# Will this change to a Trainium2 kernel pass its check?

The kernel runs 3 model parts in a row (gemma1b, dsv2, olmo1) on the 8 cores of one Trainium2 chip. It is written with Tile and Bass and kept as a source tree under src/, which a build step joins into one file. The check builds it, runs it in the instruction-level simulator with the race detector on, and compares the outputs with a reference. The source before the change passes.

## The change

~~~diff
--- a/src/dsv2/layer.py
+++ b/src/dsv2/layer.py
@@ -17,14 +17,14 @@
         freed[k] = s.dve.up(nc.vector.scalar_tensor_tensor(w[:, k, :], w[:, k, :], g(k), term, ALU.mult, ALU.add))
     else:
         freed[k] = s.dve.up(nc.vector.tensor_scalar(w[:, k, :], w[:, k, :], g(k), None, ALU.mult))
-def folding(env, m, w, tiles):
+def fold_kv(env, m, tiles):
     freed = {}
-    return (w, m.wtmp, env.c.gain), lambda s, i: [fold(env.nc, s, m, env.c, w, k, freed) for k in tiles(i)]
-def fold_q(env, m, tiles):
-    nc = env.nc
-    uses, work = folding(env, m, m.wq, lambda i: tiles)
-    with env.lanes.section("dsv2.fold_q", list(uses)) as s:
-        work(s, 0)
+    return (m.wkv, m.wtmp, env.c.gain), lambda s, i: [fold(env.nc, s, m, env.c, m.wkv, k, freed) for k in tiles(i)]
+def fold_q(env, m):
+    nc, freed = env.nc, {}
+    with env.lanes.section("dsv2.fold_q", [m.wq, m.wtmp, env.c.gain]) as s:
+        for k in range(G):
+            fold(nc, s, m, env.c, m.wq, k, freed)
     with env.lanes.section("dsv2.pack", [m.wq, m.wqr]) as s:
         q = m.wq[:, :G, :].rearrange("p k (h e) -> p k h e", h=2)[:, :, :, 128:192]
         s.pool.up(nc.gpsimd.tensor_copy(m.wqr[:].rearrange("p k (h e) -> p k h e", h=2), q))
--- a/src/gemma1b/config.py
+++ b/src/gemma1b/config.py
@@ -3,6 +3,7 @@
 OWN = 48
 SPLIT = 5
 FIRST = 32
+EARLY = 4
 LATE = 7
 HIDDEN = 864
 HIDDEN_TILES = [(m * 128, min(128, HIDDEN - m * 128)) for m in range(7)]
--- a/src/gemma1b/ffn.py
+++ b/src/gemma1b/ffn.py
@@ -29,10 +29,10 @@
         s.release(m.hall0, m.hall1, m.gate, m.up0, m.up1, m.act, *b[:3])
         out = ffn.in_halves(SPLIT, m.parta0, m.parta1)
         _lower(nc, s, m, b[3:7], range(TILES), m.hida, out, ready, 8 * FIRST, (SPLIT, m.parta0, m.parta1), lambda i: other[1](s, i))
-def lift_piece(env, m, first, last, banks=(0, 1, 2), other=((), None)):
+def lift_piece(env, m, first, last, banks=(0, 1, 2)):
     nc, lanes, b = env.nc, env.lanes, [env.banks[i] for i in banks]
-    with lanes.section("gemma.lift", [m.hallc, m.gate, m.up0, m.up1, m.act, m.hidb, *b[: min(3, last - first)], *other[0]]) as s:
-        _lift(nc, s, m, b[0:3], TILES_ROWS[first:last], m.hidb, lambda k: m.hallc[:, :, k, :], 8 * (OWN - FIRST), between=other[1] and (lambda i: other[1](s, i)))
+    with lanes.section("gemma.lift", [m.hallc, m.gate, m.up0, m.up1, m.act, m.hidb, *b[: min(3, last - first)]]) as s:
+        _lift(nc, s, m, b[0:3], TILES_ROWS[first:last], m.hidb, lambda k: m.hallc[:, :, k, :], 8 * (OWN - FIRST))
 def lower_piece(env, m, first, last):
     nc, lanes, b = env.nc, env.lanes, env.banks
     with lanes.section("gemma.lower", [m.hidb, (m.down0, m.down1)[first // SPLIT], (m.down0, m.down1)[(last - 1) // SPLIT], m.partb, *b[3 : 3 + min(3, last - first)]]) as s:
--- a/src/gemma1b/keys.py
+++ b/src/gemma1b/keys.py
@@ -1,17 +1,18 @@
 from src.common import norms
 from src.common.consts import ALU, gain
 from src.gemma1b import entry, heads
-from src.gemma1b.config import OWN, TILES
+from src.gemma1b.config import EARLY, OWN, TILES
 def run(env, m, t):
     nc, lanes, c, b = env.nc, env.lanes, env.c, env.banks
-    uses = [m.xgo, m.sq, m.wk, m.wv, m.kprod, m.kraw, m.ksq, m.krs, m.rs, m.kvo, c.ones, c.gain, c.eps, c.cs1, *b[:4], b[7]]
+    uses = [m.xgo, m.sq, m.wk0, m.wk1, m.wv, m.kprod, m.kraw, m.ksq, m.krs, m.rs, m.kvo, c.ones, c.gain, c.eps, c.cs1, *b[:4], b[7]]
     with lanes.section("gemma.keys", uses + entry.query_uses(env, m, t)) as s:
         pe, act, dve = s.pe, s.act, s.dve
         s.warm()
         ready = []
         for bank, part in ((b[1], 0), (b[3], 1)):
             for k in range(TILES):
-                last = nc.tensor.matmul(bank[:, :OWN], m.wk[:, k, 128 * part : 128 * part + 128], m.xgo[:, k, :], start=k == 0, stop=k == TILES - 1)
+                w = m.wk0[:, k, :] if k < EARLY else m.wk1[:, k - EARLY, :]
+                last = nc.tensor.matmul(bank[:, :OWN], w[:, 128 * part : 128 * part + 128], m.xgo[:, k, :], start=k == 0, stop=k == TILES - 1)
             ready.append(pe.up(last))
         counts, raws = heads.leave(nc, s, m.ksq, m.kraw, b[1][:, :OWN], b[3][:, :OWN], gain(c, "gemma1b_g_kn"), ready)
         of_x = pe.up(norms.total(nc, c.ones, b[7][:, :OWN], lambda k: m.sq[:, k, :], TILES))
--- a/src/gemma1b/layer.py
+++ b/src/gemma1b/layer.py
@@ -1,9 +1,10 @@
-from src.gemma1b.config import HIDDEN_TILES, LATE, SPLIT, WIDTH
+from src.gemma1b.config import EARLY, HIDDEN_TILES, LATE, SPLIT, WIDTH
 def rows(env, name):
     return env.ins["gemma1b_" + name].rearrange("(k p) n -> p k n", p=128)
 def attention_loads(env, m):
     runs = lambda name: env.ins["gemma1b_" + name].rearrange("(p k) n -> p k n", k=9)
-    return (m.wk, runs("w_k")), (m.wq, runs("w_q")), (m.wv, runs("w_v")), (m.wo, rows(env, "w_o"))
+    k = runs("w_k")
+    return (m.wk0, k[:, :EARLY, :]), (m.wk1, k[:, EARLY:, :]), (m.wq, runs("w_q")), (m.wv, runs("w_v")), (m.wo, rows(env, "w_o"))
 def lift_loads(env, m):
     up = rows(env, "w_up")
     return (m.gate, rows(env, "w_gate")), (m.up0, up[:, :LATE, :]), (m.up1, up[:, LATE:, :])
--- a/src/gemma1b/plan.py
+++ b/src/gemma1b/plan.py
@@ -1,6 +1,7 @@
 from src.common.arena import BF16, CONST, F32, WEIGHT as W, WORK as A
 TABLE = {
-    "wk": (W, [128, 9, 256], BF16),
+    "wk0": (W, [128, 4, 256], BF16),
+    "wk1": (W + 2048, [128, 5, 256], BF16),
     "wv": (W + 4608, [128, 9, 256], BF16),
     "wq": (W + 9216, [128, 9, 256], BF16),
     "wo": (W + 13824, [128, 2, 1152], BF16),
--- a/src/schedule.py
+++ b/src/schedule.py
@@ -49,10 +49,10 @@
         tail(env, g, d, o, outs)
 def gemma_attention(env, g, d, t):
     nc, tc, stream = env.nc, env.tc, env.stream
-    wk, wq, wv, wo = g_layer.attention_loads(env, g)
+    wk0, wk1, wq, wv, wo = g_layer.attention_loads(env, g)
     nc.scalar.preload_act_table_set(LOG_EXP)
     pid = nc.sync.partition_id()
-    for loads in (setup.first_gains(env.ins, t), [wk]):
+    for loads in ([wk0], setup.first_gains(env.ins, t), [wk1]):
         stream.batch(*loads, queue=nc.scalar)
     rows = g_entry.own_rows(env.ins, g, pid), g_entry.query_rows(env.ins, g, pid)
     stream.run(([rows[0]], setup.own_angles(env.ins, t, pid), [rows[1]], [wv], [wq], setup.query_angles(env.ins, env.c, t, pid)))
@@ -93,7 +93,7 @@
     stream.run((down0, [more["w_kv"]], down1, [more["w_q"]], [more["w_lift"]]))
     d_ffn.prepare(env, d.gate0, d.gate1, d.up0)
     d_keys.prepare(env, d)
-    g_ffn.first(env, g, d_layer.folding(env, d, d.wkv, lambda i: [i] if i < 5 else range(5, 9) if i == 8 else []))
+    g_ffn.first(env, g, d_layer.fold_kv(env, d, lambda i: [i] if i < 5 else range(5, 9) if i == 8 else []))
 def dsv2_attention(env, d, g, o):
     nc, tc, stream = env.nc, env.tc, env.stream
     lifts = d_layer.lift_loads(env, d)
@@ -105,7 +105,7 @@
         more = d_layer.attention_loads(env, d)
         stream.batch(lifts[0])
         d_layer.pack_kv(env, d)
-        g_ffn.lift_piece(env, g, 0, 4, other=d_layer.folding(env, d, d.wq, lambda i: [i]))
+        g_ffn.lift_piece(env, g, 0, 4)
         nc.scalar.preload_act_table_set(LOG_EXP)
         g_fold.run(env, g, False, d.y0a)
         r.gather(2, d.y0a[:, :FOLDED, :])
@@ -115,12 +115,12 @@
         stream.sent(env.lanes, [g.pause])
         stream.gate()
         stream.run((more["w_o"], *([load] for load in lifts[1:3])))
-        d_layer.fold_q(env, d, range(4, 9))
+        d_layer.fold_q(env, d)
         nc.scalar.preload_act_table_set(GELU)
         g_ffn.lift_piece(env, g, 4, 7, banks=(3, 4, 0))
         d_ffn.prepare(env, d.up1)
         d_ffn.prepare_lower(env, d)
-        stream.batch(lifts[3])
+        stream.run(([lifts[3]], d_layer.lower_loads(env, d)[0]))
         nc.scalar.preload_act_table_set(LOG_EXP)
         d_queries.squares(env, d)
         d_queries.products(env, d, 0)
@@ -139,10 +139,10 @@
         r.scatter(1, d.part0[:])
         d_mix.products(env, d, 1)
         r.scatter(2, d.part1[:])
-        g_ffn.lower_piece(env, g, 0, 3)
+        g_ffn.lower_piece(env, g, 0, 4)
         d_attn_out.run(env, d, False)
         r.gather(3, d.h2a[:])
-        g_ffn.lower_piece(env, g, 3, 9)
+        g_ffn.lower_piece(env, g, 4, 9)
         r.scatter(6, g.partb[:])
         d_attn_out.run(env, d, True)
         r.gather(4, d.h2b0[:])
@@ -153,7 +153,7 @@
 def dsv2_ffn(env, d, g, o):
     stream = env.stream
     stream.gate()
-    stream.run(d_layer.lower_loads(env, d))
+    stream.batch(*d_layer.lower_loads(env, d)[1])
     more = o_layer.loads(env, o)
     stream.run((more["k"][:2], more["k"][2:]))
     env.nc.scalar.preload_act_table_set(LOG_EXP)
~~~

## Review

The change moves loads, splits wk, and moves dsv2 folding work between sections. Which order do the streams, gates, sections and gathers in src/schedule.py have before the change?

~~~text
$ cat -n src/schedule.py | sed -n '1,80p'
1	import src.dsv2.attn_out as d_attn_out
2	import src.dsv2.ffn as d_ffn
3	import src.dsv2.fold as d_fold
4	import src.dsv2.keys as d_keys
5	import src.dsv2.latent as d_latent
6	import src.dsv2.layer as d_layer
7	import src.dsv2.mix as d_mix
8	import src.dsv2.output as d_output
9	import src.dsv2.plan as d_plan
10	import src.dsv2.queries as d_queries
11	import src.dsv2.scores as d_scores
12	import src.gemma1b.attn_out as g_attn_out
13	import src.gemma1b.entry as g_entry
14	import src.gemma1b.ffn as g_ffn
15	import src.gemma1b.fold as g_fold
16	import src.gemma1b.keys as g_keys
17	import src.gemma1b.layer as g_layer
18	import src.gemma1b.mix as g_mix
19	import src.gemma1b.output as g_output
20	import src.gemma1b.plan as g_plan
21	import src.gemma1b.queries as g_queries
22	import src.gemma1b.scores as g_scores
23	import src.olmo1.cache as o_cache
24	import src.olmo1.entry as o_entry
25	import src.olmo1.layer as o_layer
26	import src.olmo1.mix as o_mix
27	import src.olmo1.output as o_output
28	import src.olmo1.plan as o_plan
29	import src.olmo1.scores as o_scores
30	import src.olmo1.token as o_token
31	from src.common import setup
32	from src.common.consts import GELU, LOG_EXP, SILU
33	from src.common.env import Env
34	from src.common.exchange import Round, on_rank0
35	from src.dsv2.config import FOLDED, OWN, SPLIT
36	def run(tc, ins, outs, stack):
37	    nc = tc.nc
38	    env = Env(tc, ins, stack)
39	    g = env.arena.lay("gemma", g_plan.TABLE)
40	    d = env.arena.lay("dsv2", d_plan.TABLE)
41	    o = env.arena.lay("olmo", o_plan.TABLE)
42	    t = setup.place(nc, env.arena)
43	    with tc.manual_schedule():
44	        gemma_attention(env, g, d, t)
45	        gemma_ffn(env, g, d)
46	        dsv2_attention(env, d, g, o)
47	        dsv2_out(env, d, g, o)
48	        dsv2_ffn(env, d, g, o)
49	        tail(env, g, d, o, outs)
50	def gemma_attention(env, g, d, t):
51	    nc, tc, stream = env.nc, env.tc, env.stream
52	    wk, wq, wv, wo = g_layer.attention_loads(env, g)
53	    nc.scalar.preload_act_table_set(LOG_EXP)
54	    pid = nc.sync.partition_id()
55	    for loads in (setup.first_gains(env.ins, t), [wk]):
56	        stream.batch(*loads, queue=nc.scalar)
57	    rows = g_entry.own_rows(env.ins, g, pid), g_entry.query_rows(env.ins, g, pid)
58	    stream.run(([rows[0]], setup.own_angles(env.ins, t, pid), [rows[1]], [wv], [wq], setup.query_angles(env.ins, env.c, t, pid)))
59	    setup.identity(nc, env.lanes, env.c, t)
60	    with Round(tc, [g.kvall[:], g.ysums0[:], g.ysums1[:], g.hall0[:], g.hall1[:], g.hallc[:]]) as r:
61	        g_entry.own(env, g, t)
62	        setup.fill_gains(nc, env.lanes, env.arena, env.c, t)
63	        setup.fill_own(nc, env.lanes, env.arena, env.c, t)
64	        g_keys.run(env, g, t)
65	        r.gather(0, g.kvo[:])
66	        stream.sent(env.lanes)
67	        stream.gate()
68	        lifts = g_layer.lift_loads(env, g)
69	        stream.run(([wo], [lifts[0]]))
70	        setup.fill_queries(nc, env.lanes, env.arena, env.c, t)
71	        setup.mask(nc, env.lanes, env.c, t)
72	        g_queries.run(env, g)
73	        g_scores.run(env, g)
74	        g_entry.residual(env, g)
75	        setup.load_rest(nc, env.ins, env.c, t)
76	        g_mix.run(env, g)
77	        r.scatter(1, g.yhead0[:])
78	        r.scatter(2, g.yhead1[:])
79	        stream.sent(env.lanes)
80	        stream.gate()
~~~

The start of src/schedule.py shows wk issued on the scalar queue by stream.batch with the gains first, then stream.run for the others. What follows in gemma_ffn, dsv2_attention, dsv2_out and dsv2_ffn, in particular the order of gates, batches and lower pieces?

~~~text
$ cat -n src/schedule.py | sed -n '80,159p'
80	        stream.gate()
81	        stream.run(([lifts[1]], [lifts[2]]))
82	        g_attn_out.run(env, g)
83	        r.gather(3, g.h20[:])
84	        r.gather(4, g.h21[:])
85	        r.gather(5, g.h2c[:])
86	        stream.sent(env.lanes, [g.pause, g.pause, g.pause])
87	        setup.fill_rest(nc, env.lanes, env.arena, env.c, t)
88	def gemma_ffn(env, g, d):
89	    stream = env.stream
90	    stream.gate()
91	    down0, down1 = g_layer.lower_loads(env, g)
92	    more = d_layer.attention_loads(env, d)
93	    stream.run((down0, [more["w_kv"]], down1, [more["w_q"]], [more["w_lift"]]))
94	    d_ffn.prepare(env, d.gate0, d.gate1, d.up0)
95	    d_keys.prepare(env, d)
96	    g_ffn.first(env, g, d_layer.folding(env, d, d.wkv, lambda i: [i] if i < 5 else range(5, 9) if i == 8 else []))
97	def dsv2_attention(env, d, g, o):
98	    nc, tc, stream = env.nc, env.tc, env.stream
99	    lifts = d_layer.lift_loads(env, d)
100	    with Round(tc, [g.sumsa0[:], g.sumsa1[:], d.yall0[:], d.yall1[:], d.latall[:]]) as r:
101	        r.scatter(0, g.parta0[:])
102	        r.scatter(1, g.parta1[:])
103	        stream.sent(env.lanes)
104	        stream.gate()
105	        more = d_layer.attention_loads(env, d)
106	        stream.batch(lifts[0])
107	        d_layer.pack_kv(env, d)
108	        g_ffn.lift_piece(env, g, 0, 4, other=d_layer.folding(env, d, d.wq, lambda i: [i]))
109	        nc.scalar.preload_act_table_set(LOG_EXP)
110	        g_fold.run(env, g, False, d.y0a)
111	        r.gather(2, d.y0a[:, :FOLDED, :])
112	        r.gather(3, d.y0a[:, FOLDED:, :])
113	        d_latent.run(env, d)
114	        r.gather(4, d.lat[:])
115	        stream.sent(env.lanes, [g.pause])
116	        stream.gate()
117	        stream.run((more["w_o"], *([load] for load in lifts[1:3])))
118	        d_layer.fold_q(env, d, range(4, 9))
119	        nc.scalar.preload_act_table_set(GELU)
120	        g_ffn.lift_piece(env, g, 4, 7, banks=(3, 4, 0))
121	        d_ffn.prepare(env, d.up1)
122	        d_ffn.prepare_lower(env, d)
123	        stream.batch(lifts[3])
124	        nc.scalar.preload_act_table_set(LOG_EXP)
125	        d_queries.squares(env, d)
126	        d_queries.products(env, d, 0)
127	        d_keys.rotary(env, d)
128	        d_queries.products(env, d, 1)
129	        d_queries.turn(env, d)
130	        d_keys.run(env, d)
131	    env.nc.gpsimd.tensor_copy(env.c.y0t[:, :, :OWN], d.y0a[:])
132	    d_scores.run(env, d)
133	def dsv2_out(env, d, g, o):
134	    stream = env.stream
135	    with Round(env.tc, [d.sumsx[:], d.sums0[:], d.sums1[:], d.hall2a[:], d.hall2b0[:], d.hall2b1[:], g.sumsb[:]]) as r:
136	        d_mix.start(env, d)
137	        r.scatter(0, d.partx[:])
138	        d_mix.products(env, d, 0)
139	        r.scatter(1, d.part0[:])
140	        d_mix.products(env, d, 1)
141	        r.scatter(2, d.part1[:])
142	        g_ffn.lower_piece(env, g, 0, 3)
143	        d_attn_out.run(env, d, False)
144	        r.gather(3, d.h2a[:])
145	        g_ffn.lower_piece(env, g, 3, 9)
146	        r.scatter(6, g.partb[:])
147	        d_attn_out.run(env, d, True)
148	        r.gather(4, d.h2b0[:])
149	        r.gather(5, d.h2b1[:])
150	        stream.sent(env.lanes, [g.pause, g.pause, g.pause])
151	        env.nc.scalar.preload_act_table_set(SILU)
152	        d_ffn.lift(env, d)
153	def dsv2_ffn(env, d, g, o):
154	    stream = env.stream
155	    stream.gate()
156	    stream.run(d_layer.lower_loads(env, d))
157	    more = o_layer.loads(env, o)
158	    stream.run((more["k"][:2], more["k"][2:]))
159	    env.nc.scalar.preload_act_table_set(LOG_EXP)
~~~

The start of src/schedule.py shows the order of the first loads and gathers up to the gate at line 80. Which files of src hold a definition of a class or function, so that stream and lanes can be found?

~~~text
$ grep -rnE '^class |def (batch|run|gate|sent|section|release|take|lay|gather|scatter|up|between)\b' src
src/olmo1/mix.py:4:def run(env, m):
src/olmo1/cache.py:4:def run(env, m, chunk):
src/olmo1/token.py:3:def run(env, m):
src/gemma1b/mix.py:4:def run(env, m):
src/gemma1b/queries.py:4:def run(env, m):
src/gemma1b/fold.py:4:def run(env, m, second, out):
src/gemma1b/scores.py:4:def run(env, m):
src/gemma1b/attn_out.py:4:def run(env, m):
src/gemma1b/keys.py:5:def run(env, m, t):
src/schedule.py:36:def run(tc, ins, outs, stack):
src/common/arena.py:5:class Arena:
src/common/arena.py:12:    def lay(self, prefix, table):
src/common/stream.py:1:class Stream:
src/common/stream.py:7:    def sent(self, lanes, pause=()):
src/common/stream.py:15:    def gate(self):
src/common/stream.py:17:    def batch(self, *loads, queue=None):
src/common/stream.py:29:    def run(self, batches):
src/common/order.py:2:class Line:
src/common/order.py:5:    def up(self, ins):
src/common/order.py:9:class Section:
src/common/order.py:22:    def release(self, *tensors):
src/common/order.py:35:class Lanes:
src/common/order.py:40:    def section(self, name, uses):
src/common/env.py:5:class Env:
src/common/exchange.py:4:class Round:
src/common/exchange.py:16:    def gather(self, i, mine, pattern="R p n t -> S p R n t"):
src/common/exchange.py:18:    def scatter(self, i, mine, pattern="R p S n t -> S p R n t"):
src/dsv2/latent.py:5:def run(env, m):
src/dsv2/scores.py:3:def run(env, m):
src/dsv2/attn_out.py:5:def run(env, m, second):
src/dsv2/keys.py:21:def run(env, m):
src/build.py:43:class Module:
~~~

The second half of src/schedule.py shows lower_loads in dsv2_ffn after a gate, and lifts[3] batched at line 123; the grep put Stream in src/common/stream.py. How does Stream order batches, gates, sent and its queue argument?

~~~text
$ cat -n src/common/stream.py | sed -n '1,60p'
1	class Stream:
2	    DEPTH = 8
3	    def __init__(self, tc):
4	        self.tc, self.turn = tc, 0
5	        self.sems = [tc.alloc_semaphore(f"stream{i}") for i in range(self.DEPTH)]
6	        self.left, self.ticks, self.need = tc.alloc_semaphore("left"), 0, 0
7	    def sent(self, lanes, pause=()):
8	        with lanes.section("sent", list(pause[:1])) as s:
9	            s.pool.up(self.tc.nc.gpsimd.nop())
10	            for t in pause:
11	                self.tc.nc.gpsimd.wait_ge(s.pool.sem, s.pool.n)
12	                s.pool.up(self.tc.nc.gpsimd.memset(t[:], 0.0))
13	            self.tc.nc.gpsimd.nop().then_inc(self.left, 1)
14	        self.ticks += 1
15	    def gate(self):
16	        self.need = self.ticks
17	    def batch(self, *loads, queue=None):
18	        queue = queue or self.tc.nc.sync
19	        sem = self.sems[self.turn % self.DEPTH]
20	        loads = list(loads)
21	        tensors = list({id(load[0]): load[0] for load in loads}.values())
22	        with self.tc.tile_critical(name=f"load{self.turn}", done={(sem, 16 * len(loads)): [t[:] for t in tensors]}):
23	            if self.need:
24	                queue.wait_ge(self.left, self.need)
25	                self.need = 0
26	            for tensor, source, *dst in loads:
27	                queue.dma_start(dst[0] if dst else tensor[:], source).then_inc(sem, 16)
28	        self.turn += 1
29	    def run(self, batches):
30	        for loads in batches:
31	            self.batch(*loads)
32	def pieces(tensor, source, cuts, dst=None):
33	    dst = tensor[:] if dst is None else dst
34	    edges = [0, *cuts, source.shape[1]]
35	    return [(tensor, source[:, a:z, :], dst[:, a:z, :]) for a, z in zip(edges, edges[1:])]
~~~

The grep put Line, Section and Lanes in src/common/order.py. How does a section order the engines, how does release act, and are the uses it lists what protects a tile?

~~~text
$ cat -n src/common/order.py | sed -n '1,70p'
1	ENGINES = ("pe", "act", "dve", "pool")
2	class Line:
3	    def __init__(self, sem):
4	        self.sem, self.n = sem, 0
5	    def up(self, ins):
6	        ins.then_inc(self.sem, 1)
7	        self.n += 1
8	        return self.n
9	class Section:
10	    def __init__(self, tc, name, sems, uses):
11	        self.tc, self.name, self.uses, self.done = tc, name, list(uses), {}
12	        self.lines = {e: Line(sems[e]) for e in ENGINES}
13	        self.early = set()
14	    def __enter__(self):
15	        self.pe, self.act, self.dve, self.pool = (self.lines[e] for e in ENGINES)
16	        self.ctx = self.tc.tile_critical(name=self.name, done=self.done)
17	        self.ctx.__enter__()
18	        return self
19	    def free(self, line, count, *tensors):
20	        self.done.setdefault((line.sem, count), []).extend(t[:] for t in tensors)
21	        self.early |= {id(t) for t in tensors}
22	    def release(self, *tensors):
23	        for line in self.lines.values():
24	            if line.n:
25	                self.free(line, line.n, *tensors)
26	    def warm(self):
27	        self.pool.up(self.tc.nc.gpsimd.nop())
28	    def __exit__(self, *exc):
29	        if exc[0] is None:
30	            last = [t[:] for t in self.uses if id(t) not in self.early]
31	            for line in self.lines.values():
32	                if line.n:
33	                    self.done.setdefault((line.sem, line.n), []).extend(last)
34	        return self.ctx.__exit__(*exc)
35	class Lanes:
36	    RING = 4
37	    def __init__(self, tc):
38	        self.tc, self.turn = tc, 0
39	        self.sets = [{e: tc.alloc_semaphore(f"lane_{e}{i}") for e in ENGINES} for i in range(self.RING)]
40	    def section(self, name, uses):
41	        sems = self.sets[self.turn % self.RING]
42	        self.turn += 1
43	        return Section(self.tc, name, sems, uses)
~~~

The change shows gemma tiles at W and above. Which tiles does src/dsv2/plan.py place where, including wq, wkv, wtmp, up1, down tiles and wqr?

~~~text
$ cat -n src/dsv2/plan.py | sed -n '1,80p'
1	from src.common.arena import BF16, CONST, F32, WEIGHT as W, WORK as A
2	TABLE = {
3	    "wkv": (W + 69312, [128, 16, 576], BF16),
4	    "wq": (W + 87744, [128, 16, 384], BF16),
5	    "wqr": (W + 100032, [128, 9, 128], BF16),
6	    "lift": (W + 104128, [128, 4, 512], BF16),
7	    "wo": (W + 108224, [128, 2, 2048], BF16),
8	    "gate0": (W + 116480, [128, 5568], BF16),
9	    "gate1": (W + 127616, [128, 5568], BF16),
10	    "up0": (W, [128, 5568], BF16),
11	    "up1": (W + 11136, [128, 5568], BF16),
12	    "down0": (W + 22272, [128, 6, 1024], BF16),
13	    "down1": (W + 34560, [128, 6, 1024], BF16),
14	    "wkr": (A + 25152, [128, 9, 128], BF16),
15	    "wtmp": (A + 39712, [128, 2, 576], F32),
16	    "y0a": (CONST + 5536, [128, 9, 32], BF16),
17	    "yall0": (W + 138752, [128, 8, 5, 32], BF16),
18	    "yall1": (W + 141312, [128, 8, 4, 32], BF16),
19	    "sqall": (W + 143360, [128, 9, 256], BF16),
20	    "rsq": (A + 53952, [128, 2], F32),
21	    "xga": (A + 13280, [128, 16, 6], F32),
22	    "xgb": (A + 13664, [128, 16, 26], F32),
23	    "sq": (A + 15328, [128, 9, 32], BF16),
24	    "sqa": (A + 15328, [128, 16, 6], BF16),
25	    "sqb": (A + 15520, [128, 16, 26], BF16),
26	    "lv": (A + 13280, [128, 4, 256], BF16),
27	    "rs": (A + 17376, [128, 32], F32),
28	    "lat": (A + 17504, [128, 5, 32], BF16),
29	    "latg": (A + 17824, [128, 4, 32], F32),
30	    "lsq": (A + 18336, [128, 4, 32], BF16),
31	    "lrs": (A + 18592, [128, 32], F32),
32	    "mixa": (A + 18720, [128, 2, 48], BF16),
33	    "mixb": (A + 18912, [128, 2, 208], BF16),
34	    "latall": (A + 29920, [128, 8, 5, 32], BF16),
35	    "q": (A + 32480, [128, 3, 256], BF16),
36	    "kn": (A + 34016, [128, 2, 256], BF16),
37	    "kr": (A + 16352, [128, 2, 256], BF16),
38	    "v": (A + 36064, [128, 2, 256], BF16),
39	    "t": (A + 47008, [128, 2, 256], F32),
40	    "kt": (A + 20736, [128, 2, 256], F32),
41	    "sm": (W + 146944, [128, 4, 256], F32),
42	    "st": (A + 53888, [128, 16], F32),
43	    "p": (W + 138752, [128, 4, 256], BF16),
44	    "inv": (W + 140800, [128, 2, 256], F32),
45	    "pt": (W + 144896, [128, 2, 2, 256], BF16),
46	    "partx": (A + 37088, [128, 8, 16, 6], BF16),
47	    "part0": (A + 38624, [128, 8, 8, 26], BF16),
48	    "part1": (A + 41952, [128, 8, 8, 26], BF16),
49	    "sumsx": (A + 22848, [128, 8, 16, 6], BF16),
50	    "sums0": (A + 24384, [128, 8, 8, 26], BF16),
51	    "sums1": (A + 27712, [128, 8, 8, 26], BF16),
52	    "x1": (A + 32480, [128, 16, 32], F32),
53	    "h2a": (A + 16352, [128, 16, 6], BF16),
54	    "h2b0": (A + 16544, [128, 8, 26], BF16),
55	    "h2b1": (A + 16960, [128, 8, 26], BF16),
56	    "hall2a": (A + 3328, [128, 8, 16, 6], BF16),
57	    "hall2b0": (A + 4864, [128, 8, 8, 26], BF16),
58	    "hall2b1": (A + 8192, [128, 8, 8, 26], BF16),
59	    "ha": (A + 17504, [128, 16, 48], BF16),
60	    "hb0": (A + 37088, [128, 8, 208], BF16),
61	    "hb1": (A + 40416, [128, 8, 208], BF16),
62	    "act": (A + 34560, [128, 3, 208], F32),
63	    "hida": (A + 19744, [128, 6, 48], BF16),
64	    "hidb": (A, [128, 6, 208], BF16),
65	    "parta": (A + 23232, [128, 8, 16, 6], BF16),
66	    "sumsa": (A + 24768, [128, 8, 16, 6], BF16),
67	    "partb0": (A + 37920, [128, 8, 8, 26], BF16),
68	    "partb1": (A + 41248, [128, 8, 8, 26], BF16),
69	    "sumsb0": (A + 44576, [128, 8, 8, 26], BF16),
70	    "sumsb1": (A + 47904, [128, 8, 8, 26], BF16),
71	    "y1t": (A + 51232, [128, 16, 32], BF16),
72	    "nat0": (A + 23232, [128, 1024], BF16),
73	    "nat1": (A + 20736, [128, 1024], BF16),
74	}
~~~

The change to src/gemma1b/plan.py splits wk at W into wk0 and wk1 at W + 2048. Where do the other gemma tiles lie, and do the halves fill the same bytes as before?

~~~text
$ cat -n src/gemma1b/plan.py | sed -n '1,80p'
1	from src.common.arena import BF16, CONST, F32, WEIGHT as W, WORK as A
2	TABLE = {
3	    "wk": (W, [128, 9, 256], BF16),
4	    "wv": (W + 4608, [128, 9, 256], BF16),
5	    "wq": (W + 9216, [128, 9, 256], BF16),
6	    "wo": (W + 13824, [128, 2, 1152], BF16),
7	    "gate": (W + 22080, [128, 9, 864], BF16),
8	    "up0": (W + 37632, [128, 7, 864], BF16),
9	    "up1": (W + 49728, [128, 2, 864], BF16),
10	    "down0": (W + 53184, [128, 7, 640], BF16),
11	    "down1": (W + 62144, [128, 7, 512], BF16),
12	    "xo": (A, [128, 1152], BF16),
13	    "xt": (A + 2304, [128, 9, 48], F32),
14	    "sq": (A + 4032, [128, 9, 48], BF16),
15	    "xg": (A + 4896, [128, 9, 48], F32),
16	    "rs": (A + 49600, [128, 48], F32),
17	    "kprod": (A + 6624, [128, 4, 48], F32),
18	    "ksq": (A + 7392, [128, 2, 48], BF16),
19	    "krs": (A + 7584, [128, 48], F32),
20	    "kvo": (A + 7776, [128, 4, 48], BF16),
21	    "kvall": (A + 8160, [128, 8, 4, 48], BF16),
22	    "xgo": (A + 11232, [128, 9, 48], BF16),
23	    "xq": (W + 69312, [128, 2, 1152], BF16),
24	    "sqq": (W + 73920, [128, 9, 192], BF16),
25	    "xgq": (A + 20544, [128, 9, 192], BF16),
26	    "vt": (A + 47008, [128, 2, 384], BF16),
27	    "v": (A + 43168, [128, 3, 256], BF16),
28	    "qprod": (A + 15168, [128, 4, 192], F32),
29	    "qsq": (A + 18240, [128, 2, 192], BF16),
30	    "rq": (A + 19008, [128, 2], F32),
31	    "rs2": (A + 19072, [128, 48], F32),
32	    "pause": (W + 79744, [128, 1024], BF16),
33	    "qt": (A + 19776, [128, 2, 192], BF16),
34	    "sm": (A + 20544, [128, 2, 384], F32),
35	    "p": (A + 23616, [128, 2, 384], BF16),
36	    "inv": (A + 25152, [128, 192], F32),
37	    "qraw": (A + 25920, [128, 2, 192], F32),
38	    "kraw": (A + 27456, [128, 2, 48], F32),
39	    "pt": (A + 28224, [128, 3, 192], BF16),
40	    "st": (A + 29376, [128, 16], F32),
41	    "mix": (A + 29440, [128, 2, 192], BF16),
42	    "yhead0": (A + 15168, [128, 8, 5, 24], BF16),
43	    "yhead1": (A + 17088, [128, 8, 4, 24], BF16),
44	    "ysums0": (A + 49792, [128, 8, 5, 24], BF16),
45	    "ysums1": (A + 51712, [128, 8, 4, 24], BF16),
46	    "t": (A + 30208, [128, 9, 48], F32),
47	    "h20": (A + 31936, [128, 5, 32], BF16),
48	    "h21": (A + 32256, [128, 4, 32], BF16),
49	    "h2c": (A + 32512, [128, 9, 16], BF16),
50	    "x1": (A + 45280, [128, 9, 32], F32),
51	    "x1b": (CONST + 1920, [128, 9, 16], F32),
52	    "hall0": (A + 32800, [128, 8, 5, 32], BF16),
53	    "hall1": (A + 35360, [128, 8, 4, 32], BF16),
54	    "hallc": (A + 37408, [128, 8, 9, 16], BF16),
55	    "act": (A, [128, 3, 256], F32),
56	    "hida": (A + 3072, [128, 7, 256], BF16),
57	    "hidb": (A + 52096, [128, 7, 128], BF16),
58	    "parta0": (A + 6912, [128, 8, 5, 32], BF16),
59	    "parta1": (A + 9472, [128, 8, 4, 32], BF16),
60	    "partb": (A, [128, 8, 9, 16], BF16),
61	    "sumsa0": (A + 20544, [128, 8, 5, 32], BF16),
62	    "sumsa1": (A + 23104, [128, 8, 4, 32], BF16),
63	    "sumsb": (A + 49792, [128, 8, 9, 16], BF16),
64	    "fold": (A + 11520, [128, 9, 32], F32),
65	    "fsq": (A + 12672, [128, 9, 32], BF16),
66	    "nat": (A + 20736, [128, 1152], BF16),
67	}
~~~

The change to src/dsv2/layer.py replaces folding by fold_kv and makes fold_q run all G tiles. What does fold write and wait on, and which tiles do lift_loads and lower_loads name?

~~~text
$ cat -n src/dsv2/layer.py | sed -n '1,70p'
1	from src.common.consts import ACT, ALU, gain
2	from src.common.stream import pieces
3	from src.dsv2.config import GEMMA_TILES as G, TILES
4	def rows(env, name):
5	    return env.ins["dsv2_" + name].rearrange("(k p) n -> p k n", p=128)
6	def attention_loads(env, m):
7	    loads = {name: (w, rows(env, name)) for w, name in ((m.wkv, "w_kv"), (m.wq, "w_q"), (m.lift, "w_lift"))}
8	    loads["w_o"] = pieces(m.wo, rows(env, "w_o"), (1,))
9	    return loads
10	def fold(nc, s, m, c, w, k, freed):
11	    g = lambda k: gain(c, "dsv2_g_a")[:, k : k + 1]
12	    if k + G < TILES:
13	        term = m.wtmp[:, k % 2, : w.shape[2]]
14	        if k - 2 in freed:
15	            nc.scalar.wait_ge(s.dve.sem, freed[k - 2])
16	        nc.vector.wait_ge(s.act.sem, s.act.up(nc.scalar.activation(term, w[:, k + G, :], ACT.Copy, scale=g(k + G))))
17	        freed[k] = s.dve.up(nc.vector.scalar_tensor_tensor(w[:, k, :], w[:, k, :], g(k), term, ALU.mult, ALU.add))
18	    else:
19	        freed[k] = s.dve.up(nc.vector.tensor_scalar(w[:, k, :], w[:, k, :], g(k), None, ALU.mult))
20	def folding(env, m, w, tiles):
21	    freed = {}
22	    return (w, m.wtmp, env.c.gain), lambda s, i: [fold(env.nc, s, m, env.c, w, k, freed) for k in tiles(i)]
23	def fold_q(env, m, tiles):
24	    nc = env.nc
25	    uses, work = folding(env, m, m.wq, lambda i: tiles)
26	    with env.lanes.section("dsv2.fold_q", list(uses)) as s:
27	        work(s, 0)
28	    with env.lanes.section("dsv2.pack", [m.wq, m.wqr]) as s:
29	        q = m.wq[:, :G, :].rearrange("p k (h e) -> p k h e", h=2)[:, :, :, 128:192]
30	        s.pool.up(nc.gpsimd.tensor_copy(m.wqr[:].rearrange("p k (h e) -> p k h e", h=2), q))
31	def pack_kv(env, m):
32	    with env.lanes.section("dsv2.pack", [m.wkv, m.wkr]) as s:
33	        kv = m.wkv[:, :G, 512:576].unsqueeze(2).to_broadcast([128, G, 2, 64])
34	        s.pool.up(env.nc.gpsimd.tensor_copy(m.wkr[:].rearrange("p k (r e) -> p k r e", r=2), kv))
35	def lift_loads(env, m):
36	    out = []
37	    for name, tensors in (("w_gate", (m.gate0, m.gate1)), ("w_up", (m.up0, m.up1))):
38	        for i, t in enumerate(tensors):
39	            out.append((t, rows(env, name)[:, 8 * i : 8 * i + 8, :], t[:, : 8 * 684].rearrange("p (k n) -> p k n", k=8)))
40	    return out
41	def lower_loads(env, m):
42	    out = []
43	    for i, t in enumerate((m.down0, m.down1)):
44	        down = env.ins["dsv2_w_down"][:, 1024 * i : 1024 * i + 1024]
45	        out.append([(t, down[:640, :].rearrange("(k p) n -> p k n", p=128), t[:, :5, :]), (t, down[640:, :], t[:44, 5, :])])
46	    return out
~~~

Stream, Section, both plans and src/dsv2/layer.py were printed: dsv2 down0 at W + 22272 lies in gemma gate, W + 22080 to W + 37632, so the early down0 load could overwrite it, the wq folding moves wholly into fold_q, and stream semaphores shift in a ring of 8. The change touches lift_piece in src/gemma1b/ffn.py, and the schedule calls the unchanged lower_piece for 0 to 4 and 4 to 9 instead of 0 to 3 and 3 to 9. Which banks do _lift and _lower use?

~~~text
$ cat -n src/gemma1b/ffn.py | sed -n '1,70p'
1	from src.common import ffn
2	from src.common.consts import ACT
3	from src.gemma1b.config import FIRST, HIDDEN_TILES, LATE, OWN, SPLIT, TILES
4	TILES_ROWS = [(i, rows) for i, (_, rows) in enumerate(HIDDEN_TILES)]
5	AT = [at for at, _ in HIDDEN_TILES]
6	ROWS = [rows for _, rows in HIDDEN_TILES]
7	def _lift(nc, s, m, banks, tiles, hid, moving, columns, split=0, between=None):
8	    return ffn.lift(
9	        nc, s, banks, tiles, TILES,
10	        lambda i, k: m.gate[:, k, AT[i] : AT[i] + ROWS[i]],
11	        lambda i, k: m.up0[:, k, AT[i] : AT[i] + ROWS[i]] if k < LATE else m.up1[:, k - LATE, AT[i] : AT[i] + ROWS[i]],
12	        moving,
13	        ACT.Gelu_apprx_tanh, lambda i: m.act[:, i, :], lambda i: hid[: ROWS[i], i, :], columns, split, between=between,
14	    )
15	def _lower(nc, s, m, banks, outs, hid, out, ready, columns, halves=None, between=None):
16	    down = lambda n, k: m.down0[: ROWS[k], k, 128 * n : 128 * n + 128] if n < SPLIT else m.down1[: ROWS[k], k, 128 * (n - SPLIT) : 128 * (n - SPLIT) + 128]
17	    ffn.lower(
18	        nc, s, banks, outs, len(ROWS), down,
19	        lambda k: hid[: ROWS[k], k, :], ready,
20	        out, columns, lambda bank: bank.rearrange("p (c t) -> p c t", c=8), halves, between,
21	    )
22	def first(env, m, other):
23	    nc, b = env.nc, env.banks
24	    uses = [m.hall0, m.hall1, m.gate, m.up0, m.up1, m.down0, m.down1, m.act, m.hida, m.parta0, m.parta1, *b[:7], *other[0]]
25	    with env.lanes.section("gemma.ffn", uses) as s:
26	        s.warm()
27	        moving = lambda k: m.hall0[:, :, k, :] if k < SPLIT else m.hall1[:, :, k - SPLIT, :]
28	        ready = _lift(nc, s, m, b[0:6], TILES_ROWS, m.hida, moving, 8 * FIRST, SPLIT)
29	        s.release(m.hall0, m.hall1, m.gate, m.up0, m.up1, m.act, *b[:3])
30	        out = ffn.in_halves(SPLIT, m.parta0, m.parta1)
31	        _lower(nc, s, m, b[3:7], range(TILES), m.hida, out, ready, 8 * FIRST, (SPLIT, m.parta0, m.parta1), lambda i: other[1](s, i))
32	def lift_piece(env, m, first, last, banks=(0, 1, 2), other=((), None)):
33	    nc, lanes, b = env.nc, env.lanes, [env.banks[i] for i in banks]
34	    with lanes.section("gemma.lift", [m.hallc, m.gate, m.up0, m.up1, m.act, m.hidb, *b[: min(3, last - first)], *other[0]]) as s:
35	        _lift(nc, s, m, b[0:3], TILES_ROWS[first:last], m.hidb, lambda k: m.hallc[:, :, k, :], 8 * (OWN - FIRST), between=other[1] and (lambda i: other[1](s, i)))
36	def lower_piece(env, m, first, last):
37	    nc, lanes, b = env.nc, env.lanes, env.banks
38	    with lanes.section("gemma.lower", [m.hidb, (m.down0, m.down1)[first // SPLIT], (m.down0, m.down1)[(last - 1) // SPLIT], m.partb, *b[3 : 3 + min(3, last - first)]]) as s:
39	        _lower(nc, s, m, b[3:6], range(first, last), m.hidb, lambda n: m.partb[:, :, n, :], (), 8 * (OWN - FIRST))
~~~

src/schedule.py calls prepare, prepare_lower and lift of src/dsv2/ffn.py around the moved down0 load. Which tiles and rows do these write and read, on which engines?

~~~text
$ cat -n src/dsv2/ffn.py | sed -n '1,75p'
1	from src.common import ffn
2	from src.common.consts import ACT, ALU
3	from src.dsv2.config import FIRST, HIDDEN_ROWS, OWN, SPLIT, TILES
4	TILES_ROWS = list(enumerate(HIDDEN_ROWS))
5	def prepare(env, *tensors):
6	    for t in tensors:
7	        env.nc.gpsimd.memset(t[:, 8 * 684 :], 0.0)
8	def prepare_lower(env, m):
9	    for t in (m.down0, m.down1):
10	        env.nc.gpsimd.memset(t[:, 5, :], 0.0)
11	def _lift(nc, s, m, banks, tiles, hid, moving, columns, split):
12	    return ffn.lift(
13	        nc, s, banks, tiles, TILES,
14	        *(lambda i, k, w=w: w[k // 8][:, 684 * (k % 8) + 128 * i : 684 * (k % 8) + 128 * i + 128] for w in ((m.gate0, m.gate1), (m.up0, m.up1))),
15	        moving,
16	        ACT.Silu, lambda i: m.act[:, i, :], lambda i: hid[: HIDDEN_ROWS[i], i, :], columns, split,
17	    )
18	def _lower(nc, s, m, banks, outs, hid, out, ready, columns, beside=None, halves=None):
19	    ffn.lower(
20	        nc, s, banks, outs, 6,
21	        lambda n, k: (m.down0, m.down1)[n // SPLIT][:, k, 128 * (n % SPLIT) : 128 * (n % SPLIT) + 128],
22	        lambda k: hid[:, k, :], ready,
23	        out, columns, lambda bank: bank.rearrange("p (c t) -> p c t", c=8), halves, beside=beside,
24	    )
25	def lift(env, m):
26	    nc, b = env.nc, env.banks
27	    n, last_rows = 8 * FIRST, HIDDEN_ROWS[-1]
28	    with env.lanes.section("dsv2.lift", [m.ha, m.gate0, m.gate1, m.up0, m.up1, m.act, m.hida, *b[:7]]) as s:
29	        pe, act, dve = s.pe, s.act, s.dve
30	        clear = dve.up(nc.vector.memset(m.hida[:, 5, :], 0.0))
31	        tiles = range(len(HIDDEN_ROWS))
32	        def products(into, i, halves, w):
33	            for k in range(8 * halves.start, 8 * halves.stop):
34	                stationary = w[k // 8][:, 684 * (k % 8) + 128 * i : 684 * (k % 8) + 128 * i + 128]
35	                last = nc.tensor.matmul(into, stationary, m.ha[:, k, :], start=k == 0, stop=k == TILES - 1)
36	            return last
37	        for i in tiles:
38	            last = products(b[0][:, n * i : n * i + n], i, slice(0, 2), (m.gate0, m.gate1))
39	        gates = pe.up(last)
40	        for i in tiles:
41	            products(b[1 + i][:, :n], i, slice(0, 1), (m.up0, m.up1))
42	        ups = [pe.up(products(b[1 + i][:, :n], i, slice(1, 2), (m.up0, m.up1))) for i in tiles]
43	        nc.scalar.wait_ge(pe.sem, gates)
44	        lit = m.act[:].rearrange("p a b -> p (a b)")
45	        nc.scalar.activation(lit[:, : 5 * n], b[0][:, : 5 * n], ACT.Silu)
46	        done = act.up(nc.scalar.activation(lit[:last_rows, 5 * n : 6 * n], b[0][:last_rows, 5 * n : 6 * n], ACT.Silu))
47	        nc.vector.wait_ge(act.sem, done)
48	        nc.vector.wait_ge(dve.sem, clear)
49	        for i in tiles:
50	            rows = HIDDEN_ROWS[i]
51	            nc.vector.wait_ge(pe.sem, ups[i])
52	            dve.up(nc.vector.tensor_tensor(m.hida[:rows, i, :], lit[:rows, n * i : n * i + n], b[1 + i][:rows, :n], ALU.mult))
53	def lower(env, m):
54	    nc, b = env.nc, env.banks
55	    with env.lanes.section("dsv2.lower", [m.hida, m.down0, m.down1, m.parta, *b[:4]]) as s:
56	        _lower(nc, s, m, b[:4], range(TILES), m.hida, lambda n: m.parta[:, :, n, :], (), 8 * FIRST)
57	def pack(nc, s, m):
58	    return s.dve.up(nc.vector.tensor_copy(m.ha[:].rearrange("p n (c t) -> p c n t", c=8), m.hall2a[:]))
59	def pack_more(env, m):
60	    for hall, out in ((m.hall2b0, m.hb0), (m.hall2b1, m.hb1)):
61	        with env.lanes.section("dsv2.pack_more", [hall, out]) as s:
62	            s.dve.up(env.nc.vector.tensor_copy(out[:].rearrange("p n (c t) -> p c n t", c=8), hall[:]))
63	def lift_piece(env, m, first, last, split=0):
64	    nc, banks = env.nc, env.banks[:6] if split else env.banks[5 : 5 + min(3, last - first)]
65	    with env.lanes.section("dsv2.lift", [m.hb0, m.hb1, m.gate0, m.gate1, m.up0, m.up1, m.act, m.hidb, *banks]) as s:
66	        if last == len(HIDDEN_ROWS):
67	            nc.vector.wait_ge(s.dve.sem, s.dve.up(nc.vector.memset(m.hidb[:, 5, :], 0.0)))
68	        _lift(nc, s, m, banks, TILES_ROWS[first:last], m.hidb, lambda k: (m.hb0, m.hb1)[k // SPLIT][:, k % SPLIT, :], 8 * (OWN - FIRST), split)
69	def lower_piece(env, m, first, last, beside=((), lambda s: None)):
70	    nc, b = env.nc, env.banks
71	    parts, downs = (m.partb0, m.partb1), (m.down0, m.down1)
72	    halves = range(first // SPLIT, (last - 1) // SPLIT + 1)
73	    with env.lanes.section("dsv2.lower", [m.hidb, *(t[h] for t in (downs, parts) for h in halves), *b[5 : 5 + min(3, last - first)], *beside[0]]) as s:
74	        _lower(nc, s, m, b[5:8], range(first, last), m.hidb, lambda n: parts[n // SPLIT][:, :, n % SPLIT, :], (), 8 * (OWN - FIRST), beside[1](s), (SPLIT, *parts) if len(halves) > 1 else None)
~~~

src/common/order.py and src/common/stream.py lean on tile_critical with done semaphores, and no line of them clears a semaphore. The Stream ring has 8 semaphores and the Lanes ring has 4 sets of one semaphore per engine, and the change puts each stream batch behind the first ones one turn later. Which pages of docs speak of done counts, semaphore reuse or clearing in a critical section?

~~~text
$ grep -rnE 'done=|tile_critical' docs
(library or docs, not printed)
~~~

The grep pointed to docs/trainium-docs/programming-models/02-tile.md, lines 118 to 160, for the rules of critical sections with done counts. How are done counts counted, and may two pending sections share a semaphore?

~~~text
$ cat -n docs/trainium-docs/programming-models/02-tile.md | sed -n '116,175p'
(library or docs, not printed)
~~~

Lines 147 to 161 of the tile page say that done counts start at section entry and that, on a semaphore listed in done=, an increment is held back until the count of the section before is complete; line 174 excepts increments from other cores.

## Verdict

1. The change splits wk, reorders first loads, moves folding of dsv2 wq k 0 to 3 into fold_q, loads dsv2 down0 at line 123, and regroups lower pieces.
2. wk0 takes 4*256*2 = 2048 bytes, so wk1 at W + 2048 ends at W + 4608, where wv starts. keys.py lists both.
3. Heaviest risk: dsv2 down0 (W + 22272 to W + 34560) lies in gemma gate (W + 22080 to W + 37632). The line 155 gate stood ahead before. Now lift_piece(4, 7) at line 120 and prepare_lower's memset at line 122 precede the load in the trace. In the printed plans, gemma gate is the one other tile that shares bytes with down0.
4. fold_q: ACT reads wq rows 9 to 15, DVE writes rows 0 to 8; ACT waits freed[k - 2] before reusing a wtmp half, DVE waits for ACT. Queries follow fold_q.
5. Stream ring: batch 8 now repeats sems[0] after wk0. By 02-tile.md, an increment of a semaphore listed in done=, unless it comes from another core, is held back until the count of the section before is complete. The earlier loads on a ring semaphore are traced ahead, so likely no cycle.
6. lower_piece(4, 9) lists down0 and down1. Banks 3 to 5 are listed.
7. The kernel likely passes.

Forecast: passes.

## The check

~~~text
tile_stack_gemma1b_dsv2_olmo1.py: 48 modules, 1900 lines
Relative error of output 0 in the simulator: 4.981e-03
Relative error of output 1 in the simulator: 6.575e-03
Relative error of output 2 in the simulator: 7.441e-03
1 passed
~~~

## What the pass rests on

The check passed with three relative errors of 4.981e-03, 6.575e-03 and 7.441e-03, which agrees with the verdict but isolates none of its reasons. The early down0 load over gemma gate weighed most. Which exact lines of the changed src/schedule.py stand around lift_piece(4, 7) and that load?

~~~text
$ cat -n src/schedule.py | sed -n '97,132p'
97	def dsv2_attention(env, d, g, o):
98	    nc, tc, stream = env.nc, env.tc, env.stream
99	    lifts = d_layer.lift_loads(env, d)
100	    with Round(tc, [g.sumsa0[:], g.sumsa1[:], d.yall0[:], d.yall1[:], d.latall[:]]) as r:
101	        r.scatter(0, g.parta0[:])
102	        r.scatter(1, g.parta1[:])
103	        stream.sent(env.lanes)
104	        stream.gate()
105	        more = d_layer.attention_loads(env, d)
106	        stream.batch(lifts[0])
107	        d_layer.pack_kv(env, d)
108	        g_ffn.lift_piece(env, g, 0, 4)
109	        nc.scalar.preload_act_table_set(LOG_EXP)
110	        g_fold.run(env, g, False, d.y0a)
111	        r.gather(2, d.y0a[:, :FOLDED, :])
112	        r.gather(3, d.y0a[:, FOLDED:, :])
113	        d_latent.run(env, d)
114	        r.gather(4, d.lat[:])
115	        stream.sent(env.lanes, [g.pause])
116	        stream.gate()
117	        stream.run((more["w_o"], *([load] for load in lifts[1:3])))
118	        d_layer.fold_q(env, d)
119	        nc.scalar.preload_act_table_set(GELU)
120	        g_ffn.lift_piece(env, g, 4, 7, banks=(3, 4, 0))
121	        d_ffn.prepare(env, d.up1)
122	        d_ffn.prepare_lower(env, d)
123	        stream.run(([lifts[3]], d_layer.lower_loads(env, d)[0]))
124	        nc.scalar.preload_act_table_set(LOG_EXP)
125	        d_queries.squares(env, d)
126	        d_queries.products(env, d, 0)
127	        d_keys.rotary(env, d)
128	        d_queries.products(env, d, 1)
129	        d_queries.turn(env, d)
130	        d_keys.run(env, d)
131	    env.nc.gpsimd.tensor_copy(env.c.y0t[:, :, :OWN], d.y0a[:])
132	    d_scores.run(env, d)
~~~

The run passed, and the rule on bytes last written through the tensor that reads them is likely what would catch an overwritten gate. Where in lib/concourse is the text of that check, with its words potentially conflicting with?

~~~text
$ grep -rnE 'potentially conflicting|last written through' lib/concourse
(library or docs, not printed)
~~~

Lines 120 to 123 show lift_piece(4, 7), both prepares, then the batches of up1 and down0, and the grep pointed to lib/concourse/bass_interp_rust.pyi, line 461. What does that line say the check compares, and is it on by default?

~~~text
$ cat -n lib/concourse/bass_interp_rust.pyi | sed -n '452,472p'
(library or docs, not printed)
~~~

The stub says that with check_uninitialized_reads, on by default, a read raises if its bytes are unwritten or were written last by way of another tensor. This patch takes away the order of the down0 load after lift_piece(4, 7) and the prepares. Does the run then stop on a gemma gate read, or does the build refuse it first?

The traced order at lines 120 to 123 of src/schedule.py puts the dsv2 down0 load behind lift_piece(4, 7), the last reader of gemma gate. down0, W + 22272 to W + 34560, shares bytes with gate, W + 22080 to W + 37632. With the load traced first, PE should wait for the DMA and then read gate bytes that down0 wrote, a bad read rather than a data race, since Tile still orders the two.

~~~diff
--- a/src/schedule.py
+++ b/src/schedule.py
@@ -117,10 +117,11 @@
         stream.run((more["w_o"], *([load] for load in lifts[1:3])))
         d_layer.fold_q(env, d)
         nc.scalar.preload_act_table_set(GELU)
+        stream.batch(*d_layer.lower_loads(env, d)[0])
         g_ffn.lift_piece(env, g, 4, 7, banks=(3, 4, 0))
         d_ffn.prepare(env, d.up1)
         d_ffn.prepare_lower(env, d)
-        stream.run(([lifts[3]], d_layer.lower_loads(env, d)[0]))
+        stream.batch(lifts[3])
         nc.scalar.preload_act_table_set(LOG_EXP)
         d_queries.squares(env, d)
         d_queries.products(env, d, 0)
~~~

Bad read: the build likely passes, then the simulator should raise on a PE matmul of lift_piece(4, 7) that reads gemma_gate, with bytes potentially conflicting with dsv2_down0; likely no race detector name.

~~~text
tile_stack_gemma1b_dsv2_olmo1.py: 48 modules, 1901 lines
E   concourse.bass_interp.WorkerFailure: Worker process crashed during simulation: 1 (exit code 1), 2 (exit code 1), 3 (exit code 1), 4 (exit code 1), 5 (exit code 1), 6 (exit code 1), 8 (exit code 1)
E   Worker 1 raised RuntimeError: Attempt to read data for sbuf tensor timed_kernel/gemma_gate_116 (id: 29) accessed memory that's potentially conflicting with
E     - timed_kernel/dsv2_down0_185 (debug: Some(OpDebugInfo(OpDebugInfoData { op_name: None, tensorizer_id: None, filename: Some("tile_stack_gemma1b_dsv2_olmo1.py"), lineno: Some(22), bass_funcname: Some("common_arena__Arena.lay"), kernel_name: Some("test_tile_stack_gemma1b_dsv2_olmo1:timed_kernel"), 
E    [len(self.mem_ids) = 208]
E   caused by RuntimeError: in instruction I-1590: OpDebugInfo(OpDebugInfoData { op_name: None, tensorizer_id: None, filename: Some("tile_stack_gemma1b_dsv2_olmo1.py"), lineno: Some(214), bass_funcname: Some("common_ffn__lift.<locals>.products"), kernel_name: Some("test_tile_stack_gemma1b_dsv2_olmo1:timed_kernel"), 
E   (The other workers' errors are in this exception's `raised`, and on stderr.)
1 failed
~~~

## Why

The changed src/schedule.py traces dsv2 down0's load at line 123, behind lift_piece(4, 7) at line 120, which reads gemma gate. The plans place down0 from W + 22272, inside gate's W + 22080 to W + 37632. With done= listing true values, 02-tile.md treats tensors that alloc_sbuf_tensor_at placed on shared bytes under different names as aliases (own SBTensorHandle aside); at a section's borders and in code that lies in none, Tile orders their accesses like overlapping ones to a single tensor. With the load traced ahead of lift_piece(4, 7), worker 1 failed in the lift's products, reading gemma_gate with dsv2_down0 named as conflicting. The runs do not isolate the wk split, fold_q, the stream ring or the lower pieces. With down0's load traced behind lift_piece(4, 7), the kernel passed; with it traced ahead, a gate read failed.

Read before the verdict: src/schedule.py:1-80, src/schedule.py:80-159, src/common/stream.py:1-60, src/common/order.py:1-70, src/dsv2/plan.py:1-80, src/gemma1b/plan.py:1-80, src/dsv2/layer.py:1-70, src/gemma1b/ffn.py:1-70, src/dsv2/ffn.py:1-75, docs/trainium-docs/programming-models/02-tile.md:116-175.
